# Will this change to a Trainium2 kernel pass its check?

The kernel runs 3 model parts in a row (pe, gru, lumina) on the 8 cores of one Trainium2 chip. It is written with Tile and Bass and kept as a source tree under src/, which a build step joins into one file. The check builds it, runs it in the instruction-level simulator with the race detector on, and compares the outputs with a reference. The source before the change passes.

## The change

~~~diff
--- a/src/common/softmax.py
+++ b/src/common/softmax.py
@@ -1,10 +1,12 @@
 from src.common.names import ACT, AXIS, P
 class Pass:
     def __init__(self, banks):
-        self.banks, self.count, self.written, self.read = banks, 0, {}, {}
+        self.banks, self.count, self.written, self.read, self.before = banks, 0, {}, {}, None
     def take(self, k):
         u = self.count
         self.count += 1
+        if u == 0 and self.before:
+            k.pe.after(*self.before)
         if u >= len(self.banks):
             k.pe.after(*self.read[u - len(self.banks)])
         return u, self.banks[u % len(self.banks)]
--- a/src/pe/attention.py
+++ b/src/pe/attention.py
@@ -63,18 +63,23 @@
     if h == 1:
         k.pool.after(k.dve, s.divided[job])
         k.x.scatter(f"mix{j}", sb.pe_mixall[:, :, own : own + each], sb.pe_mix[:, :, own : own + each])
-def begin(k, p):
+def begin(k, p, n):
     s = State()
     s.maxes = [call for job in JOBS for call in max_units(k, s, job)]
-    p.turns[1, 0].hold(k.pe)
+    for t in (0, 1):
+        p.turns[t, 1].hold(k.pe)
+    p.turns[0, 0].hold(k.pe)
     k.pe.after(k.pool, p.blank)
-    for which in range(2):
-        k.pe.after(k.act, p.raw[2, which])
+    k.pe.after(k.act, n.copied[TILES - 1])
+    early, s.max_ring = s.max_ring, softmax.Pass(BANKS_MAX[:1])
     for _ in range(4):
         s.maxes.pop(0)()
+    early.before, s.max_ring = s.max_ring.read[3], early
     return s
 def run(k, p, s):
     p.turns[2, 1].hold(k.pe)
+    for which in range(2):
+        k.pe.after(k.act, p.raw[2, which])
     tables.use(k, tables.ATTENTION)
     maxes = s.maxes
     units = [unit for job in JOBS for unit in units_of(job)]
--- a/src/pe/first.py
+++ b/src/pe/first.py
@@ -1,56 +1,105 @@
 from src.common import banks, rope, tables
 from src.pe import attention, norm, project
 from src.pe.config import CHUNKS, TILES, by_block
-PRODUCTS = {5: 0, 9: 1, 11: 2}
-ANGLES = {6: 0, 8: 1, 10: 2}
-ROTATE = {9: 0, 11: 1, 13: 2}
-IDLE = {2: 10, 3: 3, 4: 3, 5: 3, 10: 2}
+IDLE = {0: 10, 1: 3, 2: 3, 3: 3}
 def blank(k):
     nc, sb = k.nc, k.sb
     k.pool.chain(nc.gpsimd.memset(sb.pe_va[:, :, 64:192], 1.0))
     k.pool.chain(nc.gpsimd.memset(sb.pe_qa[64:128, :, :], 0.0))
     return k.pool.chain(nc.gpsimd.memset(sb.pe_ka[64:128, :, :], 1.0))
+class First:
+    def __init__(self, k, loads):
+        self.k, self.loads, self.n, self.p = k, loads, norm.Norm(), project.Chunks()
+        self.angles, self.marks, self.tables = rope.Tables(k.sb.pe_angx, project.BANK_SPARE), {}, {}
+    def stats(self, *tiles):
+        for t in tiles:
+            norm.stats(self.k, self.n, t, self.loads.x[t])
+            norm.rows(self.k, self.n, t)
+    def scale(self, t):
+        norm.scale(self.k, self.n, t)
+    def turn(self, t):
+        norm.turn(self.k, self.n, t, banks.of("tile"), project.BANK_SPARE, IDLE.get(t, 0))
+    def fold(self):
+        self.scaled, self.bias = project.fold(self.k, self.loads.qkv, self.loads.early)
+    def ready(self, i):
+        self.k.pe.after(self.k.act, self.n.copied[min(4 * i + 3, TILES - 1)])
+        self.k.pe.after(self.k.dve, self.scaled)
+    def product(self, i, which):
+        project.product(self.k, self.p, i, CHUNKS[i], which)
+    def value_product(self, i):
+        self.marks[i] = project.value_product(self.k, self.p, i, CHUNKS[i])
+    def values(self, i):
+        project.values(self.k, self.p, i, CHUNKS[i], self.marks[i], self.bias)
+    def spread(self, i):
+        sb, c = self.k.sb, CHUNKS[i]
+        self.loads.angles.done(self.k.pool)
+        self.make = self.angles.spread(self.k, [(sb.pe_angn[:, a, c[0] : c[0] + c[1]], by_block(out, c)) for a, out in enumerate((sb.pe_cosT, sb.pe_sinT))])
+    def table(self, i):
+        self.tables[i] = self.make()
+    def rotate(self, i, which, bank=None):
+        project.turn(self.k, self.p, i, CHUNKS[i], self.tables[i], which, bank)
 def run(k, loads):
-    sb = k.sb
-    n, p, marks = norm.Norm(), project.Chunks(), {}
-    angles = rope.Tables(sb.pe_angx, project.BANK_SPARE)
+    f = First(k, loads)
+    f.p.blank = blank(k)
     tables.use(k, tables.GATES)
     loads.consts.done(k.pe)
-    for t in range(TILES + 4):
-        if t < TILES:
-            norm.stats(k, n, t, loads.x[t])
-            norm.rows(k, n, t)
-        if 0 <= t - 1 < TILES:
-            norm.scale(k, n, t - 1)
-        if 0 <= t - 2 < TILES:
-            k.pe.after(k.act, angles.copied)
-            norm.turn(k, n, t - 2, banks.of("tile"), project.BANK_SPARE, IDLE.get(t, 0))
-        if t == 4:
-            scaled, bias = project.fold(k, loads.qkv, loads.early)
-        i = ANGLES.get(t)
-        if i is not None:
-            loads.angles.done(k.pool)
-            c = CHUNKS[i]
-            angles.add(k, [(sb.pe_angn[:, a, c[0] : c[0] + c[1]], by_block(out, c)) for a, out in enumerate((sb.pe_cosT, sb.pe_sinT))])
-        i = ROTATE.get(t)
-        if i is not None:
-            project.turn(k, p, i, CHUNKS[i], angles.copied, 1)
-            if i < 2:
-                project.turn(k, p, i, CHUNKS[i], angles.copied, 0)
-                project.values(k, p, i, CHUNKS[i], marks[i][2], bias)
-        i = PRODUCTS.get(t)
-        if i is not None:
-            marks[i] = project.products(k, p, i, CHUNKS[i], [(k.act, n.copied[t - 2]), (k.dve, scaled)])
-            project.raw(k, p, i, CHUNKS[i][3], marks[i])
-        if t == 8:
-            p.blank = blank(k)
-        if t == 12:
-            s = attention.begin(k, p)
-    k.norms, p.last, p.angles = n, marks[2][2], angles.copied
+    f.stats(0, 1)
+    for t in range(3):
+        f.scale(t)
+        f.turn(t)
+        f.stats(t + 2)
+    f.scale(3)
+    f.fold()
+    f.turn(3)
+    f.stats(5)
+    f.scale(4)
+    f.ready(0)
+    f.product(0, 1)
+    f.turn(4)
+    f.product(0, 0)
+    f.stats(6)
+    f.scale(5)
+    f.turn(5)
+    f.value_product(0)
+    f.stats(7)
+    f.scale(6)
+    f.turn(6)
+    f.spread(0)
+    f.stats(8)
+    f.scale(7)
+    f.turn(7)
+    f.table(0)
+    f.stats(9)
+    f.spread(1)
+    f.scale(8)
+    f.ready(1)
+    f.product(1, 1)
+    f.turn(8)
+    f.scale(9)
+    f.product(1, 0)
+    f.rotate(0, 1)
+    f.turn(9)
+    f.rotate(0, 0)
+    f.value_product(1)
+    f.values(0)
+    f.table(1)
+    f.spread(2)
+    f.rotate(1, 1)
+    f.ready(2)
+    f.product(2, 1)
+    s = attention.begin(k, f.p, f.n)
+    f.product(2, 0)
+    f.table(2)
+    f.rotate(1, 0)
+    f.values(1)
+    f.value_product(2)
+    f.rotate(2, 1)
+    p = f.p
+    k.norms, p.last, p.angles = f.n, f.marks[2], f.tables[2]
     def rest():
         k.pe.after(k.act, k.act.n)
-        project.turn(k, p, 2, CHUNKS[2], angles.copied, 0, project.BANK_SPARE)
-        project.values(k, p, 2, CHUNKS[2], marks[2][2], bias)
+        f.rotate(2, 0, project.BANK_SPARE)
+        f.values(2)
     p.rest = rest
     return p, s
 
--- a/src/pe/project.py
+++ b/src/pe/project.py
@@ -29,34 +29,27 @@
 class Chunks:
     def __init__(self):
         self.raw, self.turns, self.values = {}, {}, {}
-def products(k, s, i, chunk, ready):
+def product(k, s, i, chunk, which):
     nc, sb = k.nc, k.sb
     _, _, t0, n, _, _ = chunk
-    for line, mark in ready:
-        k.pe.after(line, mark)
-    marks = {}
-    for which, bank in ((1, BANK_K), (0, BANK_Q)):
-        ps = sb.bank(bank)[:, 0:n]
-        k.pe.after(k.act, s.raw.get((i - 1, which)))
-        for c in range(KC):
-            inst = nc.tensor.matmul(ps, lhsT=sb.w_qkv[:, which, c], rhs=sb.pe_hT[:, c, t0 : t0 + n], start=(c == 0), stop=(c == KC - 1))
-        marks[which] = k.pe.mark(inst)
+    ps = sb.bank((BANK_Q, BANK_K)[which])[:, 0:n]
+    k.pe.after(k.act, s.raw.get((i - 1, which)))
+    for c in range(KC):
+        inst = nc.tensor.matmul(ps, lhsT=sb.w_qkv[:, which, c], rhs=sb.pe_hT[:, c, t0 : t0 + n], start=(c == 0), stop=(c == KC - 1))
+    k.act.after(k.pe, k.pe.mark(inst))
+    before = s.turns.get((i - 1, which))
+    k.act.after(k.dve, before.raw if before else None)
+    s.raw[i, which] = k.act.mark(nc.scalar.activation(out=sb.pe_qb[:, which, 0:n], in_=ps, func=ACT.Identity, bias=sb.v_cqk[:, which : which + 1], scale=1.0))
+def value_product(k, s, i, chunk):
+    nc, sb = k.nc, k.sb
+    _, _, t0, n, _, _ = chunk
     ps = sb.bank(BANK_V)[:, 0:n]
     k.pe.after(k.dve, s.values.get(i - 1))
     for t in range(n // P):
         for c in range(KC):
             at = t0 + t * P
             inst = nc.tensor.matmul(ps[:, t * P : (t + 1) * P], lhsT=sb.pe_hT[:, c, at : at + P], rhs=sb.w_qkv[:, 2, c], start=(c == 0), stop=(c == KC - 1))
-    marks[2] = k.pe.mark(inst)
-    return marks
-def raw(k, s, i, n, marks):
-    for which, bank in ((1, BANK_K), (0, BANK_Q)):
-        k.act.after(k.pe, marks[which])
-        before = s.turns.get((i - 1, which))
-        k.act.after(k.dve, before.raw if before else None)
-        s.raw[i, which] = k.act.mark(
-            k.nc.scalar.activation(out=k.sb.pe_qb[:, which, 0:n], in_=k.sb.bank(bank)[:, 0:n], func=ACT.Identity, bias=k.sb.v_cqk[:, which : which + 1], scale=1.0)
-        )
+    return k.pe.mark(inst)
 def turn(k, s, i, chunk, tables, which, bank=None):
     sb = k.sb
     _, _, t0, n, _, _ = chunk
~~~

## Review

The diff splits products into product and value_product in src/pe/project.py and passes self.tables[i] to project.turn in src/pe/first.py. Starting from that hunk: which banks do BANK_Q, BANK_K, BANK_V and BANK_SPARE name, and which waits do turn, values and fold set before they write a bank or a tile?

~~~text
$ cat -n src/pe/project.py | sed -n '1,80p'
1	from src.common import banks, rope
2	from src.common.names import ACT, ALU, P
3	from src.pe.config import KC
4	BANK_Q, BANK_K, BANKS_TURN, BANK_V, BANK_SPARE = (banks.of(n) for n in ("q", "k", "pair", "v", "spare"))
5	def fold(k, weights, early):
6	    nc, sb = k.nc, k.sb
7	    weights.done(k.pe)
8	    early.done(k.pe)
9	    ps, pv = sb.bank(BANK_Q), sb.bank(BANK_K)[:, 0:P]
10	    for i in range(2):
11	        for c in range(KC):
12	            nc.tensor.matmul(ps[:, i : i + 1], lhsT=sb.w_qkv[:, i, c], rhs=sb.v_ba[:, c : c + 1], start=(c == 0), stop=False)
13	        inst = nc.tensor.matmul(ps[:, i : i + 1], lhsT=sb.v_bqkv[:, i], rhs=sb.k_ones[0:1, 0:1], start=False, stop=True)
14	    qk = k.pe.mark(inst)
15	    for c in range(KC):
16	        nc.tensor.matmul(pv, lhsT=sb.v_ba[:, c : c + 1].broadcast_to([P, P]), rhs=sb.w_qkv[:, 2, c], start=(c == 0), stop=False)
17	    v = k.pe.mark(nc.tensor.matmul(pv, lhsT=sb.k_ones[0:1, :], rhs=sb.v_bqkv[:, 2], start=False, stop=True))
18	    early.done(k.dve)
19	    gains = k.dve.mark(nc.vector.tensor_copy(sb.v_gaf[:, :], sb.v_ga[:, :]))
20	    k.dve.after(k.pe, qk)
21	    nc.vector.tensor_copy(sb.v_cqk[:, :], ps[:, 0:2])
22	    k.act.after(k.pe, v)
23	    bias = k.act.mark(nc.scalar.copy(sb.pe_cvb[:, :], pv))
24	    k.dve.after(k.pe, v)
25	    k.dve.after(k.dve, gains)
26	    for c in range(KC):
27	        inst = nc.vector.tensor_scalar_mul(sb.w_qkv[:, :, c], sb.w_qkv[:, :, c], sb.v_gaf[:, c : c + 1])
28	    return k.dve.mark(inst), bias
29	class Chunks:
30	    def __init__(self):
31	        self.raw, self.turns, self.values = {}, {}, {}
32	def products(k, s, i, chunk, ready):
33	    nc, sb = k.nc, k.sb
34	    _, _, t0, n, _, _ = chunk
35	    for line, mark in ready:
36	        k.pe.after(line, mark)
37	    marks = {}
38	    for which, bank in ((1, BANK_K), (0, BANK_Q)):
39	        ps = sb.bank(bank)[:, 0:n]
40	        k.pe.after(k.act, s.raw.get((i - 1, which)))
41	        for c in range(KC):
42	            inst = nc.tensor.matmul(ps, lhsT=sb.w_qkv[:, which, c], rhs=sb.pe_hT[:, c, t0 : t0 + n], start=(c == 0), stop=(c == KC - 1))
43	        marks[which] = k.pe.mark(inst)
44	    ps = sb.bank(BANK_V)[:, 0:n]
45	    k.pe.after(k.dve, s.values.get(i - 1))
46	    for t in range(n // P):
47	        for c in range(KC):
48	            at = t0 + t * P
49	            inst = nc.tensor.matmul(ps[:, t * P : (t + 1) * P], lhsT=sb.pe_hT[:, c, at : at + P], rhs=sb.w_qkv[:, 2, c], start=(c == 0), stop=(c == KC - 1))
50	    marks[2] = k.pe.mark(inst)
51	    return marks
52	def raw(k, s, i, n, marks):
53	    for which, bank in ((1, BANK_K), (0, BANK_Q)):
54	        k.act.after(k.pe, marks[which])
55	        before = s.turns.get((i - 1, which))
56	        k.act.after(k.dve, before.raw if before else None)
57	        s.raw[i, which] = k.act.mark(
58	            k.nc.scalar.activation(out=k.sb.pe_qb[:, which, 0:n], in_=k.sb.bank(bank)[:, 0:n], func=ACT.Identity, bias=k.sb.v_cqk[:, which : which + 1], scale=1.0)
59	        )
60	def turn(k, s, i, chunk, tables, which, bank=None):
61	    sb = k.sb
62	    _, _, t0, n, _, _ = chunk
63	    cols, dst = slice(t0, t0 + n), (sb.pe_qa, sb.pe_ka)[which]
64	    k.dve.after(k.act, tables)
65	    before, t1, t2 = s.turns.get((i - 1, which)), sb.pe_t1[:, which, 0:n], sb.pe_t2[:, which, 0:n]
66	    mark = rope.products(k, sb.pe_qb[:, which, 0:n], (k.act, s.raw[i, which]), sb.pe_cosT[:, cols], sb.pe_sinT[:, cols], t1, t2, before.turned if before else None)
67	    if before:
68	        before.hold(k.pe)
69	    outs = [(slice(0, 64), dst[0:64, 0, cols], k.act), (slice(64, 128), dst[0:64, 1, cols], k.act)]
70	    s.turns[i, which] = rope.add(k, mark, BANKS_TURN[which] if bank is None else bank, n, t1, t2, outs)
71	def values(k, s, i, chunk, mark, bias):
72	    nc, sb = k.nc, k.sb
73	    _, _, t0, n, _, _ = chunk
74	    ps = sb.bank(BANK_V)[:, 0:n].rearrange("p (t f) -> p t f", f=P)
75	    a, tiles = t0 // P, n // P
76	    k.dve.after(k.pe, mark)
77	    k.dve.after(k.act, bias)
78	    for h, at in ((0, 0), (1, 192)):
79	        add = sb.pe_cvb[:, 64 * h : 64 * h + 64].unsqueeze(1).broadcast_to([P, tiles, 64])
80	        inst = nc.vector.tensor_tensor(out=sb.pe_va[:, a : a + tiles, at : at + 64], in0=ps[:, :, 64 * h : 64 * h + 64], in1=add, op=ALU.add)
~~~

src/pe/project.py lines 4-80 showed that turn waits for the tables mark on k.act and rotates through rope.products and rope.add, with before.turned and before.hold; the bank numbers are still behind banks.of. Following rope.Tables from the diff and rope.add from line 70: do add, spread and a hold method exist in src/common/rope.py, and what orders the reuse of pe_angx, BANK_SPARE, t1 and t2?

~~~text
$ cat -n src/common/rope.py | sed -n '1,80p'
1	from src.common.names import P
2	class Tables:
3	    def __init__(self, wide, bank):
4	        self.wide, self.bank, self.turned, self.copied = wide, bank, 0, 0
5	    def add(self, k, jobs):
6	        self.spread(k, jobs)()
7	    def spread(self, k, jobs):
8	        nc, sb = k.nc, k.sb
9	        k.pool.after(k.pe, self.turned)
10	        for i, (angles, _) in enumerate(jobs):
11	            n = angles.shape[1]
12	            for h in range(2):
13	                src = angles.unsqueeze(3).broadcast_to([P, n, 32, 2])
14	                spread = k.pool.mark(nc.gpsimd.tensor_copy(self.wide[:, 4 * i : 4 * i + n, h], src))
15	        return lambda: self.turn(k, jobs, spread)
16	    def turn(self, k, jobs, spread):
17	        nc, sb = k.nc, k.sb
18	        k.pe.after(k.pool, spread)
19	        k.pe.after(k.act, self.copied)
20	        ps = sb.bank_bf(self.bank)
21	        for i, (angles, _) in enumerate(jobs):
22	            for t in range(angles.shape[1]):
23	                src = self.wide[:, 4 * i + t].rearrange("p h i two -> p (h i two)")
24	                inst = nc.tensor.transpose(ps[:, (4 * i + t) * P : (4 * i + t + 1) * P], src, sb.k_ident[:, :])
25	        self.turned = k.pe.mark(inst)
26	        k.act.after(k.pe, self.turned)
27	        for i, (angles, out) in enumerate(jobs):
28	            cols = ps[:, 4 * i * P : (4 * i + angles.shape[1]) * P]
29	            self.copied = k.act.mark(nc.scalar.copy(out, cols.rearrange("p (t c b) -> p t c b", c=8, b=16)))
30	        return self.copied
31	class Turn:
32	    def __init__(self, raw, turned, read):
33	        self.raw, self.turned, self.read = raw, turned, read
34	    def hold(self, line):
35	        for pair in self.read:
36	            line.after(*pair)
37	def products(k, raw, raw_mark, cos, sin, t1, t2, free):
38	    k.dve.after(*raw_mark)
39	    k.dve.after(k.pe, free)
40	    k.nc.vector.tensor_mul(t1, raw, cos)
41	    return k.dve.mark(k.nc.vector.tensor_mul(t2, raw, sin))
42	def add(k, mark, bank, n, t1, t2, outs):
43	    nc, sb = k.nc, k.sb
44	    ps = sb.bank(bank)[:, 0:n]
45	    k.pe.after(k.dve, mark)
46	    nc.tensor.matmul(ps, lhsT=sb.k_ident[:, :], rhs=t1, start=True, stop=False)
47	    turned = k.pe.mark(nc.tensor.matmul(ps, lhsT=sb.k_turn[:, :], rhs=t2, start=False, stop=True))
48	    read = []
49	    for rows, dst, line in outs:
50	        line.after(k.pe, turned)
51	        read.append((line, line.mark((nc.scalar.copy if line is k.act else nc.vector.tensor_copy)(dst, ps[rows]))))
52	    return Turn(mark, turned, read)
~~~

src/common/rope.py lines 37-41 read the raw chunk on k.dve after a mark passed in; src/pe/project.py line 66 takes it from pe_qb[:, which] and s.raw[i, which]. The new order calls product(1, 1) before rotate(0, 1), product(1, 0) before rotate(0, 0) and product(2, 0) before rotate(1, 0), so turns.get gives None. Hazards: pe_qb overwritten, BANK_SPARE shared by tables and norm turns, max banks against products, attention reading too early. Which engines and waits do norm.stats, scale and turn carry?

~~~text
$ cat -n src/pe/norm.py | sed -n '1,80p'
1	from src.common import consts
2	from src.common.warm import warm
3	from src.common.names import ALU
4	from src.pe.config import CHUNKS, EPS, KC
5	class Norm:
6	    def __init__(self):
7	        self.stats, self.roots, self.rows, self.turned, self.copied = {}, {}, {}, {}, {}
8	def stats(k, s, t, x_batch):
9	    nc, sb, slot = k.nc, k.sb, t % 3
10	    x = sb.pe_x[:, t]
11	    x_batch.done(k.dve)
12	    nc.vector.bn_stats(sb.v_st[:, slot, 0], x[:, 0:512])
13	    m = k.dve.mark(nc.vector.bn_stats(sb.v_st[:, slot, 1], x[:, 512:1024]))
14	    k.dve.after(k.dve, m)
15	    s.stats[t] = k.dve.mark(nc.vector.bn_aggr(sb.v_mv[:, slot], sb.v_st[:, slot].rearrange("p a b -> p (a b)")))
16	def rows(k, s, t):
17	    nc, sb, slot = k.nc, k.sb, t % 3
18	    rs = sb.v_rs[:, slot : slot + 1]
19	    k.pool.after(k.dve, s.stats[t])
20	    k.pool.chain(nc.gpsimd.tensor_scalar_add(rs, sb.v_mv[:, slot, 1:2], EPS))
21	    s.roots[t] = k.pool.mark(consts.inverse_root(k, rs, 1))
22	def scale(k, s, t):
23	    nc, sb, slot = k.nc, k.sb, t % 3
24	    k.dve.after(k.pool, s.roots[t])
25	    k.dve.after(k.dve, s.stats[t])
26	    k.dve.after(k.pe, s.turned.get(t - 4))
27	    s.rows[t] = k.dve.mark(
28	        nc.vector.tensor_scalar(out=sb.pe_hn[:, t % 4], in0=sb.pe_x[:, t], scalar1=sb.v_mv[:, slot, 0:1], scalar2=sb.v_rs[:, slot : slot + 1], op0=ALU.subtract, op1=ALU.mult)
29	    )
30	def turn(k, s, t, banks, spare, idle):
31	    nc, sb, bank = k.nc, k.sb, banks[t % 2]
32	    ps = sb.bank_bf(bank).rearrange("p (k t) -> p k t", k=KC)
33	    warm(k, spare, idle)
34	    k.pe.after(k.dve, s.rows[t])
35	    k.pe.after(k.act, s.copied.get(t - 2))
36	    for c in range(KC):
37	        inst = nc.tensor.transpose(ps[:, c], sb.pe_hn[:, t % 4, c:1024:KC], sb.k_ident[:, :])
38	    s.turned[t] = k.pe.mark(inst)
39	    first, blocks, at, n, _, _ = CHUNKS[min(t // 4, 2)]
40	    dst = sb.pe_hT[:, :, at : at + n].rearrange("p k (c i b) -> p k i c b", c=8, i=blocks)[:, :, t - first]
41	    k.act.after(k.pe, s.turned[t])
42	    s.copied[t] = k.act.mark(nc.scalar.copy(dst, ps.rearrange("p k (c b) -> p k c b", b=16)))
~~~

src/pe/norm.py lines 22-42 showed scale on k.dve waiting only for pool roots, k.dve stats and PE turned marks, and turn copying on k.act; line 33 hands the spare bank to warm. Nothing there makes k.dve wait for the k.act write of raw(1, 1). The pe_qb hazard needs its placement: where is pe_qb declared, with how many copies, and where do pe_t1, pe_t2 and pe_angx lie?

~~~text
$ grep -rnE 'pe_qb|pe_t1|pe_t2|pe_angx' src
src/pe/first.py:16:    angles = rope.Tables(sb.pe_angx, project.BANK_SPARE)
src/pe/project.py:58:            k.nc.scalar.activation(out=k.sb.pe_qb[:, which, 0:n], in_=k.sb.bank(bank)[:, 0:n], func=ACT.Identity, bias=k.sb.v_cqk[:, which : which + 1], scale=1.0)
src/pe/project.py:65:    before, t1, t2 = s.turns.get((i - 1, which)), sb.pe_t1[:, which, 0:n], sb.pe_t2[:, which, 0:n]
src/pe/project.py:66:    mark = rope.products(k, sb.pe_qb[:, which, 0:n], (k.act, s.raw[i, which]), sb.pe_cosT[:, cols], sb.pe_sinT[:, cols], t1, t2, before.turned if before else None)
src/pe/plan.py:14:    ("pe_qb", A0 + 24576, (P, 2, 512), BF, "start", "qkv"),
src/pe/plan.py:15:    ("pe_t1", A0 + 26624, (P, 2, 512), BF, "start", "qkv"),
src/pe/plan.py:16:    ("pe_t2", W_DN + 40960, (P, 2, 512), BF, "start", "qkv"),
src/pe/plan.py:26:    ("pe_angx", W_DN + 43008, (P, 8, 2, 32, 2), BF, "start", "qkv"),
~~~

src/pe/plan.py line 14 gives pe_qb one shape of (P, 2, 512), indexed by which alone: the grep lists one writer, project.py line 58, and one reader, line 66, and no copy per chunk. The next matter is what a mark and a wait mean, since project.py line 66 hands over (k.act, s.raw) as the mark of the pe_qb write: where in src are after, mark and chain defined, and where are CHUNKS and the max units?

~~~text
$ grep -rnE 'def (after|mark|chain|hold|done|warm|of|max_units|max_unit|issue|flush)\b|^(CHUNKS|BANKS_MAX|TILES|KC|PAIRS|NAMES|JOBS)|BANKS_MAX|max_ring|def bank' src
src/pe/config.py:3:KC = WIDTH // P
src/pe/config.py:4:TILES = TOKENS // P
src/pe/config.py:8:CHUNKS = ((0, 4, 0, 512, 64, 0), (4, 4, 512, 512, 64, 64), (8, 2, 1024, 256, 32, 128))
src/pe/layer.py:46:    x_mark = output.own_transposed(k, loads.own, (s.max_ring.read[s.max_ring.count - 1],) * 2)
src/pe/attention.py:5:BANKS_MAX, BANKS_SCORE, BANKS_OUT = banks.of("max")[::2], banks.of("score"), banks.of("out")
src/pe/attention.py:6:JOBS = [(j, h) for j in range(len(CHUNKS)) for h in range(2)]
src/pe/attention.py:11:        self.max_ring, self.score_ring = softmax.Pass(BANKS_MAX), softmax.Pass(BANKS_SCORE)
src/pe/attention.py:13:def max_units(k, s, job):
src/pe/attention.py:20:        softmax.max_unit(k, s.max_ring, sb.pe_qa[:, h, t0 + t * P : t0 + (t + 1) * P], sb.pe_ka[:, h], k0, width, sb.pe_m2[:, h, t, i : i + 1])
src/pe/attention.py:23:        k.dve.after(*s.max_ring.read[s.max_ring.count - 1])
src/pe/attention.py:25:        s.rows[job] = softmax.max_rows(k, m, mark, tiles, s.max_ring, sb.pe_qa[64:65, h, t0 : t0 + n], k.dve)
src/gru/config.py:3:KC = 6
src/common/warm.py:1:def warm(k, bank, count):
src/common/arena.py:31:    def bank(self, first, count=1):
src/common/arena.py:33:    def bank_bf(self, first, count=1):
src/common/banks.py:60:def of(name):
src/common/lines.py:7:    def mark(self, inst):
src/common/lines.py:11:    def chain(self, inst):
src/common/lines.py:15:    def after(self, line, value):
src/common/lines.py:26:    def done(self, line):
src/common/rope.py:34:    def hold(self, line):
src/common/softmax.py:11:def max_unit(k, ring, q, keys, k0, n, out):
src/lumina/config.py:3:KC, XC = WIDTH // P, 6
src/lumina/config.py:5:TILES = TOKENS // P
src/lumina/attention.py:5:BANKS_MAX, BANKS_ROW, BANKS_SCORE, BANKS_OUT, BANK_SPARE = (banks.of(n) for n in ("l_max", "l_row", "l_score", "l_out", "warm_att"))
src/lumina/attention.py:12:        ps = sb.bank(BANKS_MAX[h])
~~~

The grep places mark, after and chain in src/common/lines.py lines 7-26 and CHUNKS in src/pe/config.py line 8 with widths 512, 512 and 256, so chunks 0 and 1 fill the same 512 columns of pe_qb. To decide whether project.py line 66 is ordered against the act write: does after wait for the named mark alone, or does it carry something wider that would order both?

~~~text
$ cat -n src/common/lines.py | sed -n '1,60p'
1	class Line:
2	    def __init__(self, tc, engine, name):
3	        self.e, self.name = engine, name
4	        self.sem = tc.alloc_semaphore(f"line_{name}")
5	        self.n = 0
6	        self.seen = {}
7	    def mark(self, inst):
8	        inst.then_inc(self.sem, 1)
9	        self.n += 1
10	        return self.n
11	    def chain(self, inst):
12	        value = self.mark(inst)
13	        self.after(self, value)
14	        return value
15	    def after(self, line, value):
16	        if value and self.seen.get(line.name, 0) < value:
17	            self.e.wait_ge(line.sem, value)
18	            self.seen[line.name] = value
19	class Batch:
20	    def __init__(self, tc, name):
21	        self.name, self.sem, self.n = name, tc.alloc_semaphore(f"batch_{name}"), 0
22	    def load(self, engine, out, in_):
23	        engine.dma_start(out=out, in_=in_).then_inc(self.sem, 16)
24	        self.n += 16
25	        return self
26	    def done(self, line):
27	        if line.seen.get(self.name, 0) < self.n:
28	            line.e.wait_ge(self.sem, self.n)
29	            line.seen[self.name] = self.n
~~~

The same grep places of at src/common/banks.py line 60, src/pe/project.py line 4 names the banks q, k, pair, v and spare, the diff names tile, and src/pe/attention.py line 5 names max. The open hazards on PSUM are the spare bank between tables and turns and the first max bank against product(2, 0) and the rotations: which bank numbers do these names hold, and do any of them coincide?

~~~text
$ cat -n src/common/banks.py | sed -n '1,66p'
1	from src.common.stages import STAGES
2	ROWS = (
3	    ("tile", (0, 1), "start", "qkv", ()),
4	    ("q", (2,), "start", "qkv", ()),
5	    ("k", (3,), "start", "qkv", ()),
6	    ("pair", (4, 5), "start", "qkv", ()),
7	    ("v", (6,), "start", "qkv", ()),
8	    ("spare", (7,), "start", "qkv", ()),
9	    ("max", (0, 1, 2, 3), "qkv", "att", ("tile", "q", "k")),
10	    ("score", (4, 5), "att", "att", ()),
11	    ("out", (6, 7), "att", "att", ()),
12	    ("own", (2, 3), "wo", "wo", ()),
13	    ("wo", (0, 1, 2, 3), "wo", "wo", ("own",)),
14	    ("norm", (4, 5), "wo", "wo", ()),
15	    ("mod", (7,), "wo", "up", ()),
16	    ("warm_wo", (6,), "wo", "wo", ()),
17	    ("up", (0, 1, 2, 3, 6, 7, 4, 5), "up", "up", ("mod",)),
18	    ("down", (0, 1, 2, 3), "down", "down", ()),
19	    ("rows0", (4, 7), "gru_out", "gru_out", ()),
20	    ("gate_rx", (0, 1), "gru", "gru", ()),
21	    ("gate_z", (2, 3), "gru", "gru", ()),
22	    ("gate_h", (4,), "gru", "gru", ()),
23	    ("state", (5, 6), "down", "gru", ()),
24	    ("warm_gru", (7,), "gru", "gru", ()),
25	    ("shift", (7, 3), "gru", "gru", ("gate_z", "warm_gru")),
26	    ("angles", (1,), "gru", "gru", ("gate_rx",)),
27	    ("late", (1, 3), "gru", "gru_out", ("gate_rx", "gate_z", "shift", "angles")),
28	    ("norm_x", (0, 2), "gru_out", "l_in", ()),
29	    ("rows1_late", (5,), "gru_out", "l_in", ()),
30	    ("warm_in", (3,), "l_in", "l_in", ()),
31	    ("pack", (0, 1, 2), "l_qkv", "l_qkv", ()),
32	    ("mean", (3, 4, 5), "l_qkv", "l_qkv", ()),
33	    ("l_v", (6, 7), "l_qkv", "l_qkv", ()),
34	    ("l_score", (0, 1, 2), "l_att", "l_att", ()),
35	    ("l_max", (3, 4, 5), "l_att", "l_att", ()),
36	    ("l_out", (3, 4, 5), "l_att", "l_att", ("l_max",)),
37	    ("l_row", (6, 7), "l_att", "l_att", ()),
38	    ("warm_att", (7,), "l_att", "l_att", ("l_row",)),
39	    ("early", (7,), "l_att", "l_att", ("l_row", "warm_att")),
40	    ("part", (0, 1, 2, 6), "l_wo", "l_wo", ()),
41	    ("sum", (7, 0), "l_wo", "l_wo", ("part",)),
42	    ("rows1_early", (2,), "l_wo", "l_wo", ("part",)),
43	    ("l_norm", (3, 4), "l_wo", "l_wo", ()),
44	    ("warm_wo2", (5,), "l_wo", "l_wo", ()),
45	    ("gate", (0, 2), "l_ff", "l_ff", ()),
46	    ("gated", (1, 6), "l_ff", "l_ff", ()),
47	    ("part2", (3, 4, 5, 7), "l_down", "l_down", ()),
48	    ("sum2", (0, 6), "l_down", "l_down", ()),
49	    ("rows2", (1, 2), "l_down", "l_down", ()),
50	)
51	def checked(rows):
52	    stage, table = STAGES.index, {}
53	    for i, (name, banks, first, last, _) in enumerate(rows):
54	        for other, others, a, b, _ in rows[:i]:
55	            meet = stage(first) <= stage(b) and stage(a) <= stage(last) and set(banks) & set(others)
56	            assert not meet or other in rows[i][4], (other, name)
57	        table[name] = banks
58	    return table
59	TABLE = checked(ROWS)
60	def of(name):
61	    banks = TABLE[name]
62	    return banks[0] if len(banks) == 1 else banks
~~~

src/common/lines.py lines 15-18 wait for the named line at the named value and nothing wider; src/common/banks.py lines 3-9 give tile banks 0 and 1, q 2, k 3, pair 4 and 5, v 6, spare 7, max 0 to 3, so max meets tile, q and k. From the attention hunk: which bank do the four early max units write, and what do they read, with s.max_ring swapped around them?

~~~text
$ cat -n src/pe/attention.py | sed -n '1,80p'
1	from src.common import banks, softmax, tables
2	from src.common.names import AXIS, P
3	from src.pe.config import CHUNKS, SCALE, TILES
4	PIECES = ((0, 640), (640, 640))
5	BANKS_MAX, BANKS_SCORE, BANKS_OUT = banks.of("max")[::2], banks.of("score"), banks.of("out")
6	JOBS = [(j, h) for j in range(len(CHUNKS)) for h in range(2)]
7	LEAD = 1
8	LATER = (1, 3)
9	class State:
10	    def __init__(self):
11	        self.max_ring, self.score_ring = softmax.Pass(BANKS_MAX), softmax.Pass(BANKS_SCORE)
12	        self.rows, self.scored, self.weighed, self.inverse, self.divided = {}, {}, {}, {}, {}
13	def max_units(k, s, job):
14	    sb, nc = k.sb, k.nc
15	    j, h = job
16	    _, _, t0, n, _, _ = CHUNKS[j]
17	    tiles = n // P
18	    def unit(t, i):
19	        k0, width = PIECES[i]
20	        softmax.max_unit(k, s.max_ring, sb.pe_qa[:, h, t0 + t * P : t0 + (t + 1) * P], sb.pe_ka[:, h], k0, width, sb.pe_m2[:, h, t, i : i + 1])
21	    def finish():
22	        m = sb.pe_m1[:, h, 0:tiles]
23	        k.dve.after(*s.max_ring.read[s.max_ring.count - 1])
24	        mark = k.dve.mark(nc.vector.reduce_max(out=m, in_=sb.pe_m2[:, h, 0:tiles], axis=AXIS.X))
25	        s.rows[job] = softmax.max_rows(k, m, mark, tiles, s.max_ring, sb.pe_qa[64:65, h, t0 : t0 + n], k.dve)
26	    return [lambda t=t, i=i: unit(t, i) for i in range(2) for t in range(tiles)] + [finish]
27	def units_of(job):
28	    tiles = 512 // CHUNKS[job[0]][3]
29	    return [(job, t, tiles) for t in range(0, TILES, tiles)]
30	def score(k, s, job, t, tiles):
31	    sb, (j, h) = k.sb, job
32	    _, _, t0, n, _, _ = CHUNKS[j]
33	    probs = (sb.pe_PT0, sb.pe_PT1)[h]
34	    if t == 0:
35	        k.pe.after(k.dve, s.rows[job])
36	    free = (k.pe, s.weighed.get((j - 1, h, t + tiles - 1)))
37	    keys = [sb.pe_ka[:, h, u * P : (u + 1) * P] for u in range(t, t + tiles)]
38	    s.scored[job, t] = softmax.score_unit(k, s.score_ring, sb.pe_qa[:, h, t0 : t0 + n], keys, n, SCALE, probs[:, t : t + tiles, 0:n], free)
39	def value(k, s, job, t, tiles):
40	    sb, (j, h) = k.sb, job
41	    n = CHUNKS[j][3]
42	    probs = (sb.pe_PT0, sb.pe_PT1)[h]
43	    if t == 0:
44	        k.pe.after(k.dve, s.divided.get((j - 1, h)))
45	    for u in range(t, t + tiles):
46	        s.weighed[j, h, u] = softmax.value_unit(k, sb.bank(BANKS_OUT[h])[:, 0:n], sb.pe_va[:, u, h * P : h * P + P], probs[:, u, 0:n], s.scored[job, t], u == 0, u == TILES - 1)
47	def invert(k, s, job):
48	    sb, (j, h) = k.sb, job
49	    n = CHUNKS[j][3]
50	    mine, sums = softmax.halves(h == 1)
51	    k.act.after(k.pe, s.weighed[j, h, TILES - 1])
52	    k.act.after(k.dve, s.divided.get((j - 1, h)))
53	    k.act.chain(softmax.log(k, sb.pe_ln[mine, 0:n], sb.bank(BANKS_OUT[h])[sums, 0:n]))
54	    s.inverse[job] = k.act.mark(softmax.inverse(k, sb.pe_rl[mine, 0:n], sb.pe_ln[mine, 0:n]))
55	def divide(k, s, job):
56	    sb, (j, h) = k.sb, job
57	    _, _, _, n, each, own = CHUNKS[j]
58	    mine = softmax.halves(h == 1)[0]
59	    src = sb.bank(BANKS_OUT[h])[mine, 0:n].rearrange("p (c w) -> p c w", w=each)
60	    rec = sb.pe_rl[mine, 0:n].rearrange("p (c w) -> p c w", w=each)
61	    k.dve.after(k.act, s.inverse[job])
62	    s.divided[job] = k.dve.mark(k.nc.vector.tensor_mul(sb.pe_mix[mine, :, own : own + each], src, rec))
63	    if h == 1:
64	        k.pool.after(k.dve, s.divided[job])
65	        k.x.scatter(f"mix{j}", sb.pe_mixall[:, :, own : own + each], sb.pe_mix[:, :, own : own + each])
66	def begin(k, p):
67	    s = State()
68	    s.maxes = [call for job in JOBS for call in max_units(k, s, job)]
69	    p.turns[1, 0].hold(k.pe)
70	    k.pe.after(k.pool, p.blank)
71	    for which in range(2):
72	        k.pe.after(k.act, p.raw[2, which])
73	    for _ in range(4):
74	        s.maxes.pop(0)()
75	    return s
76	def run(k, p, s):
77	    p.turns[2, 1].hold(k.pe)
78	    tables.use(k, tables.ATTENTION)
79	    maxes = s.maxes
80	    units = [unit for job in JOBS for unit in units_of(job)]
~~~

The grep placed warm in src/common/warm.py line 1, and src/pe/norm.py line 33 passes it bank 7 through spare with IDLE.get(t, 0), where the diff lists IDLE for turns 0 to 3 alone. The removed wait on angles.copied guarded that bank: does warm emit any write to the bank when its count is 0?

~~~text
$ cat -n src/common/warm.py | sed -n '1,20p'
1	def warm(k, bank, count):
2	    rhs = k.sb.k_mats[:, :, :].rearrange("p a b -> p (a b)")
3	    for _ in range(count):
4	        k.nc.tensor.matmul(k.sb.bank(bank), lhsT=k.sb.k_ident[:, :], rhs=rhs, start=True, stop=True)
~~~

The diff changes Pass.take in src/common/softmax.py, which the max ring of src/pe/attention.py line 11 uses. The open question for the first max bank is the order between the early pass and the later one: where does max_unit store its read mark, on which engine, and does take put the wait for read[3] ahead of the first write?

~~~text
$ cat -n src/common/softmax.py | sed -n '1,50p'
1	from src.common.names import ACT, AXIS, P
2	class Pass:
3	    def __init__(self, banks):
4	        self.banks, self.count, self.written, self.read = banks, 0, {}, {}
5	    def take(self, k):
6	        u = self.count
7	        self.count += 1
8	        if u >= len(self.banks):
9	            k.pe.after(*self.read[u - len(self.banks)])
10	        return u, self.banks[u % len(self.banks)]
11	def max_unit(k, ring, q, keys, k0, n, out):
12	    nc = k.nc
13	    u, bank = ring.take(k)
14	    ps = k.sb.bank(bank, 2)
15	    for at in range(0, n, 512):
16	        m = min(512, n - at)
17	        inst = nc.tensor.matmul(ps[:, at : at + m], lhsT=q, rhs=keys[:, k0 + at : k0 + at + m], start=True, stop=True)
18	    ring.written[u] = k.pe.mark(inst)
19	    k.dve.after(k.pe, ring.written[u])
20	    ring.read[u] = (k.dve, k.dve.mark(nc.vector.reduce_max(out=out, in_=ps[:, 0:n], axis=AXIS.X)))
21	def max_rows(k, m, mark, count, ring, q_row, copier):
22	    nc = k.nc
23	    u, bank = ring.take(k)
24	    ps = k.sb.bank(bank)[64:65, 0 : count * P]
25	    k.pe.after(k.dve, mark)
26	    for i in range(count):
27	        inst = nc.tensor.matmul(ps[:, i * P : (i + 1) * P], lhsT=m[:, i : i + 1], rhs=k.sb.k_minus[:, :], start=True, stop=True)
28	    ring.written[u] = k.pe.mark(inst)
29	    copier.after(k.pe, ring.written[u])
30	    copy = nc.scalar.copy if copier is k.act else nc.vector.tensor_copy
31	    ring.read[u] = (copier, copier.mark(copy(q_row, ps)))
32	    return ring.read[u][1]
33	def score_unit(k, ring, q, keys, n, scale, probs, probs_free):
34	    nc = k.nc
35	    u, bank = ring.take(k)
36	    ps = k.sb.bank(bank)[:, 0 : len(keys) * n].rearrange("p (t n) -> p t n", n=n)
37	    for t, tile in enumerate(keys):
38	        inst = nc.tensor.matmul(ps[:, t], lhsT=tile, rhs=q, start=True, stop=True)
39	    ring.written[u] = k.pe.mark(inst)
40	    k.act.after(k.pe, ring.written[u])
41	    k.act.after(*probs_free)
42	    ring.read[u] = (k.act, k.act.mark(nc.scalar.activation(out=probs, in_=ps, func=ACT.Exp, scale=scale)))
43	    return ring.read[u][1]
44	def value_unit(k, out, values, probs, probs_mark, first, last):
45	    k.pe.after(k.act, probs_mark)
46	    return k.pe.mark(k.nc.tensor.matmul(out, lhsT=values, rhs=probs, start=first, stop=last))
47	def halves(odd):
48	    return (slice(64, 128), slice(0, 64)) if odd else (slice(0, 64), slice(64, 128))
49	def log(k, out, sums):
50	    return k.nc.scalar.activation(out=out, in_=sums, func=ACT.Ln)
~~~

The diff's softmax.Pass(BANKS_MAX[:1]) in begin puts the early units on banks 0 and 1, since src/common/softmax.py line 14 takes two banks per unit, and line 20 stores k.dve read marks; and src/common/warm.py line 3 emits nothing at count 0. The diff also calls value_product(1) before values(0), so bank 6 lacks its wait. What decides race against wrong values: does src/common/arena.py allocate plain memory, or tracked tiles that add waits?

~~~text
$ cat -n src/common/arena.py | sed -n '1,60p'
1	from src.common.names import BF, F32, P
2	from src.common.stages import STAGES
3	FIRST, END = 16512, 229344
4	BANK = 512
5	WIDTH = {BF: 2, F32: 4}
6	def row_bytes(shape, dtype):
7	    n = WIDTH[dtype]
8	    for d in shape[1:]:
9	        n *= d
10	    return n
11	def clash(a, b):
12	    (_, at_a, shape_a, type_a, from_a, to_a), (_, at_b, shape_b, type_b, from_b, to_b) = a, b
13	    bytes_meet = at_a < at_b + row_bytes(shape_b, type_b) and at_b < at_a + row_bytes(shape_a, type_a)
14	    stage = STAGES.index
15	    return bytes_meet and stage(from_a) <= stage(to_b) and stage(from_b) <= stage(to_a)
16	class Arena:
17	    def __init__(self, nc, rows):
18	        self.rows = list(rows)
19	        for i, a in enumerate(self.rows):
20	            assert a[1] % 32 == 0 and FIRST + a[1] + row_bytes(a[2], a[3]) <= END, a
21	            for b in self.rows[:i]:
22	                assert not clash(a, b), (a, b)
23	        self._whole = {}
24	        for name, at, shape, dtype, _, _ in self.rows:
25	            self._whole[name] = nc.alloc_sbuf_tensor_at(name, list(shape), dtype, offset=FIRST + at)
26	            setattr(self, name, self._whole[name])
27	        self._psum = nc.alloc_psum_tensor("psum_banks", [P, 8 * BANK], F32)
28	    def whole(self, names):
29	        shapes = {name: shape for name, _, shape, _, _, _ in self.rows}
30	        return [*(self._whole[n][tuple(slice(None) for _ in shapes[n])] for n in names), self._psum[:, :]]
31	    def bank(self, first, count=1):
32	        return self._psum[:, first * BANK : (first + count) * BANK]
33	    def bank_bf(self, first, count=1):
34	        return self.bank(first, count).bitcast(BF)
~~~

src/common/arena.py lines 25 and 27 place SBUF tensors at fixed offsets and one PSUM tensor through nc, with whole returning full views of named tensors on line 28. That does not yet show whether Tile tracks accesses inside the stage that src/pe/first.py belongs to: where does src hand these whole views to Tile, and is the kernel body inside a critical section?

~~~text
$ grep -rnE '\.whole\(|critical|TileContext|first\.run\(|class (Kit|Kernel|K)\b|Line\(tc' src
src/main.py:16:        self.pe, self.act, self.dve = Line(tc, nc.tensor, "pe"), Line(tc, nc.scalar, "act"), Line(tc, nc.vector, "dve")
src/main.py:17:        self.pool, self.sp = Line(tc, nc.gpsimd, "pool"), Line(tc, nc.sync, "sp")
src/pe/layer.py:31:    projected, s = first.run(k, loads)
src/common/sections.py:6:    done = {(fin, len(lines)): [*k.sb.whole(uses), *(r.buf[:, :, :] for r in sends)]}
src/common/sections.py:8:    with k.tc.tile_critical(name=name, done=done):
~~~

The last grep showed whole views passed as done to tile_critical in src/common/sections.py lines 6-8, so ordering inside likely rests on the explicit Line waits. The waits read give no order between the act write and the k.dve read of pe_qb, nor between the PE write and the k.dve read of bank 6. Does the check on the changed kernel report this race?

## Verdict

1. The change reorders src/pe/first.py: product(1, 1) precedes rotate(0, 1), product(1, 0) precedes rotate(0, 0), product(2, 0) precedes rotate(1, 0), and value_product(1) precedes values(0).
2. pe_qb has one (P, 2, 512) buffer (plan.py line 14). Before, rotations 0 and 1 were issued ahead of the next raw write, whose wait is project.py lines 55-56. Now turns.get((0, 1)) is None, so act writes chunk 1 without waiting for k.dve. The k.dve read (line 66, rope.py lines 38-41) waits for raw[0, 1] and the tables, both earlier act marks; norm.py lines 24-26 add no later act wait. Nothing orders the two: fires.
3. Bank 6: project.py line 45 finds no values mark for chunk 0, so PE writes chunk 1 while values(0) on k.dve may still read: fires. PE waits at rope.py line 45 for the rotation products, which precede values(0).
4. Spare bank 7: warm emits nothing at count 0, and the table turns wait at rope.py line 19: closed.
5. Max banks: the early units use banks 0 and 1, covered by copied[9]; the later use of 2 and 3 follows the raw[2] waits, and take waits for read[3]: closed.
6. Early units read keys 0 to 639, from chunks 0 and 1, covered by the held turns: closed.
7. Line.after adds no wider wait, and sections.py line 8 uses tile_critical, so Tile likely adds none. The pe_qb race weighs most.

Forecast: data race.

## The check

~~~text
tile_stack_pe_gru_lumina.py: 47 modules, 2032 lines
E   concourse.bass_interp.WorkerRaceCondition: Worker process crashed during simulation: 1 (exit code 1), 2 (exit code 1), 3 (exit code 1), 4 (exit code 1), 5 (exit code 1), 6 (exit code 1), 7 (exit code 1), 8 (exit code 1)
E   Worker 1 raised bass_rust.RaceCondition: Single-core race (core 0)
E   WRITE(timed_kernel/pe_qb_125) without proper synchronization with prior op READ(timed_kernel/pe_qb_125) which is DVE instruction #52, but this WRITE is only synchronized with DVE instructions through #45.
E   Prior Instruction I-694 : DVE TensorTensor out=[dt.bfloat16@timed_kernel/pe_t2_127_set+512:[[1024, 128], [1, 512]]] in=[dt.bfloat16@timed_kernel/pe_qb_125_set+512:[[1024, 128], [1, 512]], dt.bfloat16@timed_kernel/pe_sinT_133_set:[[1280, 128], [1, 512]]] op=AluOpType.mult  update:S[line_dve]++1 layer=timed_kernel
E   Current Instruction I-666 : ACT Activation wait:S[line_pe]>=15 out=[dt.bfloat16@timed_kernel/pe_qb_125_set+512:[[1024, 128], [1, 512]]] in=[dt.float32@psum_banks_set+1536:[[4096, 128], [1, 512]], dt.float32@timed_kernel/v_cqk_113_set+1:[[2, 128], [1, 1]], 1, 0] func=ActivationFunctionType.Identity  update:S[line_act]++1 layer=timed_kernel
E   Prior READ AP: PhysicalAccessPattern(ap=[[1024, 128], [1, 512]], offset=512, dtype=dt.bfloat16, dynamic_ap_info=None, memref='timed_kernel/pe_qb_125', memsetref='timed_kernel/pe_qb_125_set', shape_register=None, bass_ap=None)
E   Current WRITE AP: PhysicalAccessPattern(ap=[[1024, 128], [1, 512]], offset=512, dtype=dt.bfloat16, dynamic_ap_info=None, memref='timed_kernel/pe_qb_125', memsetref='timed_kernel/pe_qb_125_set', shape_register=None, bass_ap=None)
E   Shadow view of prior READ:218
E   Shadow view of current WRITE:218
E   Prior Instruction Traceback:
E     File "test_sim_stack_pe_gru_lumina.py", line 1161, in test_tile_stack_pe_gru_lumina
E       _rtest()
E     File "test_sim_stack_pe_gru_lumina.py", line 867, in test_tile_stack_pe_gru_lumina
E       _ret = tile_stack_pe_gru_lumina_kernel(tc, ins, outs)
E     File "src/main.py:36, in tile_stack_pe_gru_lumina_kernel
E       schedule__run(k)
E     File "src/schedule.py:15, in schedule__run
E       schedule__stages(k)
E     File "src/schedule.py:20, in schedule__stages
E       y, entry, angles = pe_layer__run(k)
E     File "src/pe/layer.py:31, in pe_layer__run
E       projected, s = pe_first__run(k, loads)
E     File "src/pe/first.py:80, in pe_first__run
E       f.rotate(0, 1)
E     File "src/pe/first.py:40, in rotate
E       pe_project__turn(self.k, self.p, i, pe_config__CHUNKS[i], self.tables[i], which, bank)
E     File "src/pe/project.py:59, in pe_project__turn
E       mark = common_rope__products(k, sb.pe_qb[:, which, 0:n], (k.act, s.raw[i, which]), sb.pe_cosT[:, cols], sb.pe_sinT[:, cols], t1, t2, before.turned if before else None)
E     File "src/common/rope.py:41, in common_rope__products
E       return k.dve.mark(k.nc.vector.tensor_mul(t2, raw, sin))
E   Current Instruction Traceback:
E     File "test_sim_stack_pe_gru_lumina.py", line 1161, in test_tile_stack_pe_gru_lumina
E       _rtest()
E     File "test_sim_stack_pe_gru_lumina.py", line 867, in test_tile_stack_pe_gru_lumina
E       _ret = tile_stack_pe_gru_lumina_kernel(tc, ins, outs)
E     File "src/main.py:36, in tile_stack_pe_gru_lumina_kernel
E       schedule__run(k)
E     File "src/schedule.py:15, in schedule__run
E       schedule__stages(k)
E     File "src/schedule.py:20, in schedule__stages
...
E     File "src/pe/project.py:42, in pe_project__product
E       s.raw[i, which] = k.act.mark(nc.scalar.activation(out=sb.pe_qb[:, which, 0:n], in_=ps, func=common_names__ACT.Identity, bias=sb.v_cqk[:, which : which + 1], scale=1.0))
E   caused by RuntimeError: in instruction I-666: OpDebugInfo(OpDebugInfoData { op_name: None, tensorizer_id: None, filename: Some("tile_stack_pe_gru_lumina.py"), lineno: Some(1554), bass_funcname: Some("pe_project__product"), kernel_name: Some("test_tile_stack_pe_gru_lumina:timed_kernel"), 
E   (The other workers' errors are in this exception's `raised`, and on stderr.)
1 failed
~~~

## Finding the cause

The check reported a race: the act write of pe_qb, called from product in src/pe/project.py line 42, against the k.dve read of rotate(0, 1) at src/pe/first.py line 80, the place named in the trace. The remedy turns on space: does src/pe/plan.py leave bytes for a second pe_qb buffer, and do pe_va, pe_qa and pe_ka exist from the start, as the earlier blank needs?

~~~text
$ cat -n src/pe/plan.py | sed -n '1,60p'
1	from src.common.names import BF, F32, P
2	W_QKV, W_O, W_UP, W_DN, A0 = 4096, 10240, 26624, 92160, 157696
3	X_TILES = W_DN + 45056
4	DN_HEAD = 16
5	ROWS = (
6	    ("w_qkv", W_QKV, (P, 3, 8, P), BF, "start", "qkv"),
7	    ("w_o", W_O, (P, 8, 1024), BF, "start", "wo"),
8	    ("w_up", W_UP, (P, 8, 8, 512), BF, "start", "up"),
9	    ("w_dn", W_DN, (P, DN_HEAD, 1024), BF, "start", "down"),
10	    ("w_dn_tail", W_DN + DN_HEAD * 2048, (P, 32 - DN_HEAD, 1024), BF, "att", "down"),
11	    ("pe_x", X_TILES, (P, 10, 1024), BF, "start", "qkv"),
12	    ("pe_hT", A0, (P, 8, 1280), BF, "start", "qkv"),
13	    ("pe_hn", W_DN + 32768, (P, 4, 1024), BF, "start", "qkv"),
14	    ("pe_qb", A0 + 24576, (P, 2, 512), BF, "start", "qkv"),
15	    ("pe_t1", A0 + 26624, (P, 2, 512), BF, "start", "qkv"),
16	    ("pe_t2", W_DN + 40960, (P, 2, 512), BF, "start", "qkv"),
17	    ("pe_cvb", A0 + 28672, (P, P), F32, "start", "qkv"),
18	    ("pe_qa", A0 + 29184, (P, 2, 1280), BF, "start", "att"),
19	    ("pe_ka", A0 + 34304, (P, 2, 1280), BF, "start", "att"),
20	    ("pe_va", A0 + 39424, (P, 10, 256), BF, "start", "att"),
21	    ("pe_cosT", A0 + 44544, (P, 1280), BF, "start", "qkv"),
22	    ("pe_sinT", A0 + 47104, (P, 1280), BF, "start", "qkv"),
23	    ("pe_mixall", A0 + 49664, (P, 8, 160), BF, "start", "wo"),
24	    ("v_bqkv", A0 + 53504, (1, 3, P), BF, "start", "qkv"),
25	    ("pe_angn", A0 + 52224, (P, 2, 10, 32), BF, "start", "qkv"),
26	    ("pe_angx", W_DN + 43008, (P, 8, 2, 32, 2), BF, "start", "qkv"),
27	    ("pe_PT0", A0, (P, 10, 512), BF, "att", "att"),
28	    ("pe_PT1", A0 + 10240, (P, 10, 512), BF, "att", "att"),
29	    ("pe_m2", A0 + 20480, (P, 2, 4, 2), F32, "att", "att"),
30	    ("pe_m1", A0 + 20608, (P, 2, 4), BF, "att", "att"),
31	    ("pe_ln", A0 + 20672, (P, 512), F32, "att", "att"),
32	    ("pe_rl", A0 + 22720, (P, 512), F32, "att", "att"),
33	    ("pe_mix", A0 + 24768, (P, 8, 160), BF, "att", "wo"),
34	    ("pe_xo", A0 + 44544, (P, 2, 1024), BF, "att", "att"),
35	    ("pe_xT", A0 + 52224, (P, 8, 160), BF, "att", "wo"),
36	    ("pe_x2", A0, (P, 8, 160), F32, "wo", "down"),
37	    ("pe_x2b", A0 + 5120, (P, 8, 160), BF, "wo", "wo"),
38	    ("pe_c", A0 + 7680, (P, 8, 160), F32, "wo", "wo"),
39	    ("pe_sq", A0 + 12800, (P, 8, 160), BF, "wo", "wo"),
40	    ("pe_h2", A0 + 15360, (P, 8, 160), BF, "wo", "up"),
41	    ("pe_rstd", A0 + 17920, (P, 2, 160), F32, "wo", "wo"),
42	    ("pe_hid", A0 + 29184, (P, 32, 160), BF, "up", "down"),
43	    ("pe_y0", A0 + 19200, (P, 8, 160), BF, "down", "l_att"),
44	    ("pe_y0n", A0 + 21760, (P, 2, 1024), BF, "down", "l_qkv"),
45	)
~~~

The message shows that DVE instruction 52 read pe_qb at offset 512 elements, which is the K half, while the act write was synchronized with DVE only through 45. Two remedies stand open, a second buffer or another order. What does the changed src/pe/first.py show of the order around line 80, and which pairs of calls need the same care?

~~~text
$ cat -n src/pe/first.py | sed -n '36,106p'
36	        self.make = self.angles.spread(self.k, [(sb.pe_angn[:, a, c[0] : c[0] + c[1]], by_block(out, c)) for a, out in enumerate((sb.pe_cosT, sb.pe_sinT))])
37	    def table(self, i):
38	        self.tables[i] = self.make()
39	    def rotate(self, i, which, bank=None):
40	        project.turn(self.k, self.p, i, CHUNKS[i], self.tables[i], which, bank)
41	def run(k, loads):
42	    f = First(k, loads)
43	    f.p.blank = blank(k)
44	    tables.use(k, tables.GATES)
45	    loads.consts.done(k.pe)
46	    f.stats(0, 1)
47	    for t in range(3):
48	        f.scale(t)
49	        f.turn(t)
50	        f.stats(t + 2)
51	    f.scale(3)
52	    f.fold()
53	    f.turn(3)
54	    f.stats(5)
55	    f.scale(4)
56	    f.ready(0)
57	    f.product(0, 1)
58	    f.turn(4)
59	    f.product(0, 0)
60	    f.stats(6)
61	    f.scale(5)
62	    f.turn(5)
63	    f.value_product(0)
64	    f.stats(7)
65	    f.scale(6)
66	    f.turn(6)
67	    f.spread(0)
68	    f.stats(8)
69	    f.scale(7)
70	    f.turn(7)
71	    f.table(0)
72	    f.stats(9)
73	    f.spread(1)
74	    f.scale(8)
75	    f.ready(1)
76	    f.product(1, 1)
77	    f.turn(8)
78	    f.scale(9)
79	    f.product(1, 0)
80	    f.rotate(0, 1)
81	    f.turn(9)
82	    f.rotate(0, 0)
83	    f.value_product(1)
84	    f.values(0)
85	    f.table(1)
86	    f.spread(2)
87	    f.rotate(1, 1)
88	    f.ready(2)
89	    f.product(2, 1)
90	    s = attention.begin(k, f.p, f.n)
91	    f.product(2, 0)
92	    f.table(2)
93	    f.rotate(1, 0)
94	    f.values(1)
95	    f.value_product(2)
96	    f.rotate(2, 1)
97	    p = f.p
98	    k.norms, p.last, p.angles = f.n, f.marks[2], f.tables[2]
99	    def rest():
100	        k.pe.after(k.act, k.act.n)
101	        f.rotate(2, 0, project.BANK_SPARE)
102	        f.values(2)
103	    p.rest = rest
104	    return p, s
~~~

The race message names project.py line 42 as the writing activation and line 59 as the caller of the reading multiply. The same file holds value_product and values for bank 6, where a further missing order was traced. What do the current lines of product, value_product, turn and values say about the marks and banks that a patch must keep?

~~~text
$ cat -n src/pe/project.py | sed -n '29,80p'
29	class Chunks:
30	    def __init__(self):
31	        self.raw, self.turns, self.values = {}, {}, {}
32	def product(k, s, i, chunk, which):
33	    nc, sb = k.nc, k.sb
34	    _, _, t0, n, _, _ = chunk
35	    ps = sb.bank((BANK_Q, BANK_K)[which])[:, 0:n]
36	    k.pe.after(k.act, s.raw.get((i - 1, which)))
37	    for c in range(KC):
38	        inst = nc.tensor.matmul(ps, lhsT=sb.w_qkv[:, which, c], rhs=sb.pe_hT[:, c, t0 : t0 + n], start=(c == 0), stop=(c == KC - 1))
39	    k.act.after(k.pe, k.pe.mark(inst))
40	    before = s.turns.get((i - 1, which))
41	    k.act.after(k.dve, before.raw if before else None)
42	    s.raw[i, which] = k.act.mark(nc.scalar.activation(out=sb.pe_qb[:, which, 0:n], in_=ps, func=ACT.Identity, bias=sb.v_cqk[:, which : which + 1], scale=1.0))
43	def value_product(k, s, i, chunk):
44	    nc, sb = k.nc, k.sb
45	    _, _, t0, n, _, _ = chunk
46	    ps = sb.bank(BANK_V)[:, 0:n]
47	    k.pe.after(k.dve, s.values.get(i - 1))
48	    for t in range(n // P):
49	        for c in range(KC):
50	            at = t0 + t * P
51	            inst = nc.tensor.matmul(ps[:, t * P : (t + 1) * P], lhsT=sb.pe_hT[:, c, at : at + P], rhs=sb.w_qkv[:, 2, c], start=(c == 0), stop=(c == KC - 1))
52	    return k.pe.mark(inst)
53	def turn(k, s, i, chunk, tables, which, bank=None):
54	    sb = k.sb
55	    _, _, t0, n, _, _ = chunk
56	    cols, dst = slice(t0, t0 + n), (sb.pe_qa, sb.pe_ka)[which]
57	    k.dve.after(k.act, tables)
58	    before, t1, t2 = s.turns.get((i - 1, which)), sb.pe_t1[:, which, 0:n], sb.pe_t2[:, which, 0:n]
59	    mark = rope.products(k, sb.pe_qb[:, which, 0:n], (k.act, s.raw[i, which]), sb.pe_cosT[:, cols], sb.pe_sinT[:, cols], t1, t2, before.turned if before else None)
60	    if before:
61	        before.hold(k.pe)
62	    outs = [(slice(0, 64), dst[0:64, 0, cols], k.act), (slice(64, 128), dst[0:64, 1, cols], k.act)]
63	    s.turns[i, which] = rope.add(k, mark, BANKS_TURN[which] if bank is None else bank, n, t1, t2, outs)
64	def values(k, s, i, chunk, mark, bias):
65	    nc, sb = k.nc, k.sb
66	    _, _, t0, n, _, _ = chunk
67	    ps = sb.bank(BANK_V)[:, 0:n].rearrange("p (t f) -> p t f", f=P)
68	    a, tiles = t0 // P, n // P
69	    k.dve.after(k.pe, mark)
70	    k.dve.after(k.act, bias)
71	    for h, at in ((0, 0), (1, 192)):
72	        add = sb.pe_cvb[:, 64 * h : 64 * h + 64].unsqueeze(1).broadcast_to([P, tiles, 64])
73	        inst = nc.vector.tensor_tensor(out=sb.pe_va[:, a : a + tiles, at : at + 64], in0=ps[:, :, 64 * h : 64 * h + 64], in1=add, op=ALU.add)
74	    s.values[i] = k.dve.mark(inst)
~~~

src/pe/plan.py lines 12 and 14 show pe_hT ending at A0 + 20480 and pe_qb starting at A0 + 24576, with no row of that file between them before the att stage; pe_va, pe_qa and pe_ka are held from start. Two more pe_qb slots need 2048 bytes, so A0 + 22528 would fit. Which rows of other plans lie there from start to qkv?

~~~text
$ grep -rnE '^    \("[a-z_0-9A-Z]+", .*\(.*\), .*"(start|pe|qkv)"|^STAGES|A0\b.*=|Arena\(' src
src/main.py:21:        self.sb = Arena(tc.nc, [*consts.ROWS, *vectors.ROWS, *pe_plan.ROWS, *gru_plan.ROWS, *lumina_plan.ROWS])
src/pe/plan.py:2:W_QKV, W_O, W_UP, W_DN, A0 = 4096, 10240, 26624, 92160, 157696
src/pe/plan.py:6:    ("w_qkv", W_QKV, (P, 3, 8, P), BF, "start", "qkv"),
src/pe/plan.py:7:    ("w_o", W_O, (P, 8, 1024), BF, "start", "wo"),
src/pe/plan.py:8:    ("w_up", W_UP, (P, 8, 8, 512), BF, "start", "up"),
src/pe/plan.py:9:    ("w_dn", W_DN, (P, DN_HEAD, 1024), BF, "start", "down"),
src/pe/plan.py:11:    ("pe_x", X_TILES, (P, 10, 1024), BF, "start", "qkv"),
src/pe/plan.py:12:    ("pe_hT", A0, (P, 8, 1280), BF, "start", "qkv"),
src/pe/plan.py:13:    ("pe_hn", W_DN + 32768, (P, 4, 1024), BF, "start", "qkv"),
src/pe/plan.py:14:    ("pe_qb", A0 + 24576, (P, 2, 512), BF, "start", "qkv"),
src/pe/plan.py:15:    ("pe_t1", A0 + 26624, (P, 2, 512), BF, "start", "qkv"),
src/pe/plan.py:16:    ("pe_t2", W_DN + 40960, (P, 2, 512), BF, "start", "qkv"),
src/pe/plan.py:17:    ("pe_cvb", A0 + 28672, (P, P), F32, "start", "qkv"),
src/pe/plan.py:18:    ("pe_qa", A0 + 29184, (P, 2, 1280), BF, "start", "att"),
src/pe/plan.py:19:    ("pe_ka", A0 + 34304, (P, 2, 1280), BF, "start", "att"),
src/pe/plan.py:20:    ("pe_va", A0 + 39424, (P, 10, 256), BF, "start", "att"),
src/pe/plan.py:21:    ("pe_cosT", A0 + 44544, (P, 1280), BF, "start", "qkv"),
src/pe/plan.py:22:    ("pe_sinT", A0 + 47104, (P, 1280), BF, "start", "qkv"),
src/pe/plan.py:23:    ("pe_mixall", A0 + 49664, (P, 8, 160), BF, "start", "wo"),
src/pe/plan.py:24:    ("v_bqkv", A0 + 53504, (1, 3, P), BF, "start", "qkv"),
src/pe/plan.py:25:    ("pe_angn", A0 + 52224, (P, 2, 10, 32), BF, "start", "qkv"),
src/pe/plan.py:26:    ("pe_angx", W_DN + 43008, (P, 8, 2, 32, 2), BF, "start", "qkv"),
src/common/stages.py:1:STAGES = ("start", "qkv", "att", "wo", "up", "down", "gru", "gru_out", "l_in", "l_qkv", "l_att", "l_wo", "l_ff", "l_down", "end")
src/common/banks.py:3:    ("tile", (0, 1), "start", "qkv", ()),
src/common/banks.py:4:    ("q", (2,), "start", "qkv", ()),
src/common/banks.py:5:    ("k", (3,), "start", "qkv", ()),
src/common/banks.py:6:    ("pair", (4, 5), "start", "qkv", ()),
src/common/banks.py:7:    ("v", (6,), "start", "qkv", ()),
src/common/banks.py:8:    ("spare", (7,), "start", "qkv", ()),
src/common/banks.py:9:    ("max", (0, 1, 2, 3), "qkv", "att", ("tile", "q", "k")),
src/common/consts.py:5:    ("k_mats", 0, (P, 4, P), BF, "start", "end"),
src/common/consts.py:6:    ("k_minus", 1024, (P, P), BF, "start", "end"),
src/common/consts.py:7:    ("k_neghalf", 3200, (P, 1), F32, "start", "end"),
src/common/consts.py:8:    ("k_eps", 3232, (P, 2), F32, "start", "end"),
src/common/consts.py:9:    ("k_32th", 3968, (P, 1), BF, "start", "end"),
src/common/vectors.py:16:    ("v_rows", 1792, (P, P), BF, "start", "att"),
src/common/vectors.py:17:    ("v_cols", 2048, (P, P), F32, "start", "end"),
src/common/vectors.py:18:    ("v_bols", 2560, (P, 8), F32, "start", "end"),
src/common/vectors.py:19:    ("v_bdls", 2592, (P, 8), F32, "start", "end"),
src/common/vectors.py:20:    ("v_ba", 2624, (P, 8), BF, "start", "end"),
(54 lines in all)
~~~

The gap in src/pe/plan.py is later held by pe_ln and pe_rl from the att stage (lines 31 and 32), written on k.act in invert. Enlarging pe_qb would make chunk 2 reads meet those bytes. In which order do src files call rest, invert and value, so that rotation (2, 0) is read before invert writes?

~~~text
$ grep -rnE '\.rest\b|rest\(\)|invert\(|value\(k, s|p\.last|p\.angles|p\.rest|projected\.' src/pe
src/pe/first.py:98:    k.norms, p.last, p.angles = f.n, f.marks[2], f.tables[2]
src/pe/first.py:99:    def rest():
src/pe/first.py:103:    p.rest = rest
src/pe/layer.py:32:    k.pe.after(k.act, projected.angles)
src/pe/layer.py:36:    k.sp.after(k.pe, projected.turns[2, 0].turned)
src/pe/layer.py:37:    k.sp.after(k.dve, projected.turns[2, 0].raw)
src/pe/attention.py:39:def value(k, s, job, t, tiles):
src/pe/attention.py:47:def invert(k, s, job):
src/pe/attention.py:89:    p.rest()
src/pe/attention.py:100:            value(k, s, job, t, tiles)
src/pe/attention.py:102:                later[i + LATER[0]] = lambda job=job: invert(k, s, job)
~~~

src/pe/attention.py line 89 calls rest before line 102 queues invert, so the act copies of rotation (2, 0) precede the act writes of pe_ln and pe_rl. The former listing was cut at 40 of 54 lines, so rows of the other plans could be missing. Which rows in src/gru begin in start or qkv and could meet A0 + 22528 to A0 + 24576?

~~~text
$ grep -rnE ', "(start|qkv)", "' src/gru
(nothing)
~~~

The same listing does not cover the src/lumina rows, and Arena in src/common/arena.py line 22 refuses any clash at the build. A row that lives there from start to qkv would stop the larger pe_qb. Which rows in src/lumina begin in the start or qkv stage?

~~~text
$ grep -rnE ', "(start|qkv)", "' src/lumina
src/lumina/plan.py:16:    ("l_silu", 3264, (P, 12), BF, "start", "wo"),
src/lumina/plan.py:17:    ("l_modown", 3296, (P, 9), F32, "start", "gru"),
src/lumina/plan.py:18:    ("l_mod", 3360, (P, 8, 9), F32, "start", "end"),
src/lumina/plan.py:19:    ("l_g1", 3648, (P, 12), F32, "start", "end"),
src/lumina/plan.py:20:    ("l_g2", 3712, (P, 12), F32, "start", "end"),
src/lumina/plan.py:21:    ("l_th", 3776, (P, 12), F32, "start", "gru"),
src/lumina/plan.py:22:    ("l_c0", 3872, (P, 12), F32, "start", "gru"),
src/lumina/plan.py:28:    ("l_sh", 3936, (P, 12), BF, "start", "end"),
~~~

The constants and vectors seen so far lie at offsets below 4096, but the listing was cut after v_ba. The last rows of src/common that begin in start or qkv remain: does any of them reach the bytes from A0 + 22528 to A0 + 24576?

~~~text
$ grep -rnE '^    \(".*, "(start|qkv)", "' src/common/vectors.py
16:    ("v_rows", 1792, (P, P), BF, "start", "att"),
17:    ("v_cols", 2048, (P, P), F32, "start", "end"),
18:    ("v_bols", 2560, (P, 8), F32, "start", "end"),
19:    ("v_bdls", 2592, (P, 8), F32, "start", "end"),
20:    ("v_ba", 2624, (P, 8), BF, "start", "end"),
21:    ("v_ga", 1536, (P, 8), BF, "start", "end"),
22:    ("v_gaf", 1568, (P, 8), F32, "start", "end"),
23:    ("v_cqk", 2656, (P, 2), F32, "start", "end"),
24:    ("v_st", 1600, (P, 3, 2, 6), F32, "start", "end"),
25:    ("v_mv", 1760, (P, 3, 2), F32, "start", "end"),
26:    ("v_rs", 3840, (P, 3), F32, "start", "end"),
~~~

The greps showed no row in src/gru that begins in start or qkv, and small offsets below 4096 in src/lumina/plan.py and src/common/vectors.py, so the 2048 bytes below pe_qb are free before the att stage in the rows seen. Does a pe_qb with two slots per projection, with the value call moved ahead of the next value product, pass the check?

The message names the act write of pe_qb at offset 512 (the K half, src/pe/project.py line 42) against the k.dve multiply of rotate(0, 1) (src/pe/first.py line 80, src/common/rope.py line 41), synchronized with DVE only through 45 while the read is 52. The change issues product(1, 1) on line 76, ahead of that rotation, so turns.get((0, 1)) on project.py line 40 is None and no wait on k.dve is set. product(1, 0) and product(2, 0) also precede the rotation of the chunk before. Line 83 of first.py does the like with bank 6: value_product(1) finds no values mark, as values(0) follows on line 84. Two pe_qb slots by chunk parity, waiting for the chunk two back, keep the early products; values(0) moves ahead.

~~~diff
--- a/src/pe/first.py
+++ b/src/pe/first.py
@@ -80,8 +80,8 @@
     f.rotate(0, 1)
     f.turn(9)
     f.rotate(0, 0)
+    f.values(0)
     f.value_product(1)
-    f.values(0)
     f.table(1)
     f.spread(2)
     f.rotate(1, 1)
--- a/src/pe/plan.py
+++ b/src/pe/plan.py
@@ -11,7 +11,7 @@
     ("pe_x", X_TILES, (P, 10, 1024), BF, "start", "qkv"),
     ("pe_hT", A0, (P, 8, 1280), BF, "start", "qkv"),
     ("pe_hn", W_DN + 32768, (P, 4, 1024), BF, "start", "qkv"),
-    ("pe_qb", A0 + 24576, (P, 2, 512), BF, "start", "qkv"),
+    ("pe_qb", A0 + 22528, (P, 4, 512), BF, "start", "qkv"),
     ("pe_t1", A0 + 26624, (P, 2, 512), BF, "start", "qkv"),
     ("pe_t2", W_DN + 40960, (P, 2, 512), BF, "start", "qkv"),
     ("pe_cvb", A0 + 28672, (P, P), F32, "start", "qkv"),
--- a/src/pe/project.py
+++ b/src/pe/project.py
@@ -37,9 +37,9 @@
     for c in range(KC):
         inst = nc.tensor.matmul(ps, lhsT=sb.w_qkv[:, which, c], rhs=sb.pe_hT[:, c, t0 : t0 + n], start=(c == 0), stop=(c == KC - 1))
     k.act.after(k.pe, k.pe.mark(inst))
-    before = s.turns.get((i - 1, which))
+    before, slot = s.turns.get((i - 2, which)), 2 * (i % 2) + which
     k.act.after(k.dve, before.raw if before else None)
-    s.raw[i, which] = k.act.mark(nc.scalar.activation(out=sb.pe_qb[:, which, 0:n], in_=ps, func=ACT.Identity, bias=sb.v_cqk[:, which : which + 1], scale=1.0))
+    s.raw[i, which] = k.act.mark(nc.scalar.activation(out=sb.pe_qb[:, slot, 0:n], in_=ps, func=ACT.Identity, bias=sb.v_cqk[:, which : which + 1], scale=1.0))
 def value_product(k, s, i, chunk):
     nc, sb = k.nc, k.sb
     _, _, t0, n, _, _ = chunk
@@ -56,7 +56,7 @@
     cols, dst = slice(t0, t0 + n), (sb.pe_qa, sb.pe_ka)[which]
     k.dve.after(k.act, tables)
     before, t1, t2 = s.turns.get((i - 1, which)), sb.pe_t1[:, which, 0:n], sb.pe_t2[:, which, 0:n]
-    mark = rope.products(k, sb.pe_qb[:, which, 0:n], (k.act, s.raw[i, which]), sb.pe_cosT[:, cols], sb.pe_sinT[:, cols], t1, t2, before.turned if before else None)
+    mark = rope.products(k, sb.pe_qb[:, 2 * (i % 2) + which, 0:n], (k.act, s.raw[i, which]), sb.pe_cosT[:, cols], sb.pe_sinT[:, cols], t1, t2, before.turned if before else None)
     if before:
         before.hold(k.pe)
     outs = [(slice(0, 64), dst[0:64, 0, cols], k.act), (slice(64, 128), dst[0:64, 1, cols], k.act)]
~~~

The build should accept the larger pe_qb, since the rows seen leave its bytes free until att. The races on pe_qb and bank 6 should be gone: chunk 2 waits for the rotation of chunk 0, and value_product(1) waits for values(0). The check likely passes; an unread order elsewhere in the change is the remaining risk.

~~~text
tile_stack_pe_gru_lumina.py: 47 modules, 2032 lines
Relative error of output 0 in the simulator: 2.944e-03
Relative error of output 1 in the simulator: 4.073e-03
Relative error of output 2 in the simulator: 4.554e-03
1 passed
~~~

The fix was run again with one part left out at a time (lines of the changed kernel):
- src/pe/first.py:83: needed; without it: E   concourse.bass_interp.WorkerFailure: Worker process crashed during simulation: 1 (exit code 1), 2 (exit code 1), 3 (exit code 1), 4 (exit code 1), 5 (exit code 1), 6 (exit code 1), 7 (exit code 1)
- src/pe/first.py:84: needed; without it: E   concourse.bass_interp.WorkerRaceCondition: Worker process crashed during simulation: 1 (exit code 1), 2 (exit code 1), 3 (exit code 1), 4 (exit code 1), 5 (exit code 1), 6 (exit code 1), 7 (exit c
- src/pe/plan.py:14: needed; without it: E   IndexError: index 3 for dimension 1 is out of range [0, 2) for [128, 2, 512]. Note bass does not support negative indexing.
- src/pe/project.py:40: needed; without it: E   NameError: name 'slot' is not defined
- src/pe/project.py:42: needed; without it: E   concourse.bass_interp.WorkerRaceCondition: Worker process crashed during simulation: 1 (exit code 1), 2 (exit code 1), 3 (exit code 1), 4 (exit code 1), 5 (exit code 1), 6 (exit code 1), 7 (exit c
- src/pe/project.py:59: needed; without it: E   concourse.bass_interp.WorkerRaceCondition: Worker process crashed during simulation: 1 (exit code 1), 2 (exit code 1), 3 (exit code 1), 4 (exit code 1), 5 (exit code 1), 6 (exit code 1), 7 (exit c

## Why

In src/pe/first.py the change calls product(1, 1) before rotate(0, 1), so turns.get((0, 1)) in src/pe/project.py gives None. Line.after skips an empty value, and the activation on act overwrites the K half of pe_qb without waiting for the k.dve multiply that reads chunk 0. The first run reports this RaceCondition: the write is synchronized with DVE through #45, the read is #52. value_product(1) before values(0) likewise leaves the PE write of bank 6 without a wait for values(0), but no printed message names that bank. The version with two pe_qb slots per projection and values(0) moved ahead passed. In these runs, overwriting a pe_qb slot failed where the reader of its old contents was issued later, and held where that reader was issued first and its mark was waited for.

Read before the verdict: src/pe/project.py:1-80, src/common/rope.py:1-80, src/pe/norm.py:1-80, src/common/lines.py:1-60, src/common/banks.py:1-66, src/pe/attention.py:1-80, src/common/warm.py:1-20, src/common/softmax.py:1-50, src/common/arena.py:1-60.
